# Will this change to a Trainium2 kernel pass its check?

The kernel runs 3 model parts in a row (ditl, mixerb, mamba370) on the 8 cores of one Trainium2 chip. It is written with Tile and Bass and kept as a source tree under src/, which a build step joins into one file. The check builds it, runs it in the instruction-level simulator with the race detector on, and compares the outputs with a reference. The source before the change passes.

## The change

~~~diff
--- a/src/common/layout.py
+++ b/src/common/layout.py
@@ -11,7 +11,7 @@
         Buf("average_rows", (P,), F32, first, last),
         Buf("average4", (P,), F32, first, last),
         Buf("average3", (P,), F32, first, last),
-        Buf("own_sums", (2, P), F32, first, last),
+        Buf("own_sums", (2, P), BF16, first, last),
     ]
 class Layout:
     def __init__(self, k):
--- a/src/mamba370/config.py
+++ b/src/mamba370/config.py
@@ -7,8 +7,8 @@
 INNER = 2048
 TAPS = 4
 EPS = 1e-5
-Z, V, PG, DT = slice(0, 256), slice(256, 512), slice(512, 768), slice(768, 772)
-WIDTH = 772
+Z, V, PG = slice(0, 256), slice(256, 512), slice(512, 768)
+WIDTH = 768
 SHARDS = {
     "mamba370_w_z": (None, ALL),
     "mamba370_w_dt": (None, ALL),
--- a/src/mamba370/in_proj.py
+++ b/src/mamba370/in_proj.py
@@ -1,12 +1,12 @@
 from src.common.pe import accumulate
 from src.common.types import ACT, ALU, BF16, P
-from src.mamba370.config import DT, HEADS, PG, TAPS, UNIQUE, V, Z
+from src.mamba370.config import HEADS, PG, TAPS, UNIQUE, V, Z
 def tile_of(cols, i):
     return slice(cols.start + i * P, cols.start + (i + 1) * P)
 def steps_product(k):
-    hT, w, bank = k.sb["mamba_hT"], k.sb["mamba_w_eff"], k.ps.take((2, HEADS))
+    hT, w, bank = k.sb["mamba_hT"], k.sb["mamba_w_dt"], k.ps.take((2, HEADS))
     for t in range(2):
-        accumulate(k, bank[:, t, :], ((hT[:, c, t * P : (t + 1) * P], w[:, c, DT]) for c in range(UNIQUE)))
+        accumulate(k, bank[:, t, :], ((hT[:, c, t * P : (t + 1) * P], w[:, :, c]) for c in range(UNIQUE)))
     return bank
 def steps(k, bank, stats):
     nc, sb = k.nc, k.sb
--- a/src/mamba370/out_proj.py
+++ b/src/mamba370/out_proj.py
@@ -12,7 +12,7 @@
 def send_squares(k):
     nc, sq, bank, out = k.nc, k.sb["mamba_squares"], k.ps.take((2,)), k.sb["mamba_sq_out"]
     for t in range(2):
-        accumulate(k, bank[:, t : t + 1], ((sq[:, i, t * P : (t + 1) * P], k.const.ones32[:, :1]) for i in range(2)))
+        accumulate(k, bank[:, t : t + 1], ((sq[:, i, t * P : (t + 1) * P], k.const.ones[:, :1]) for i in range(2)))
     nc.scalar.copy(out[:], bank[:])
     k.link.scatter(k.sb["mamba_sq_in"][:], out[:], "R (S t) f -> S (R t) f", t=OWN)
 def finish(k):
@@ -20,8 +20,11 @@
     y = sb["mamba_y_in"][:].rearrange("p s i r -> p (s i) r")
     weights = [sb[f"mamba_w_o{c // 4}"][:, c % 4 : c % 4 + 1, :] for c in range(tiles)]
     rows, first, rstd, sums = [y[:, c, :] for c in range(tiles)], tiles * 3 // 4, k.small(1, "own_rstd"), k.ps.take((1,))
+    parts, steps = sb["mamba_sq_in"], k.sb["mamba_sq_steps"]
+    nc.vector.tensor_copy(steps[:, 0, :], parts[:])
+    nc.vector.tensor_tensor(steps[:, 1, :], parts[:], steps[:, 0, :], ALU.subtract)
     bank = project(k, rows[:first], weights, open=True)
-    accumulate(k, sums[:], ((k.lay.own_sums[:, g, :], sb["mamba_sq_in"][:, g : g + 1]) for g in range(2)))
+    accumulate(k, sums[:], ((k.lay.own_sums[:, g, :], steps[:, i, g : g + 1]) for i in range(2) for g in range(2)))
     project(k, rows[first:], weights[first:], bank)
     rsqrt(k, rstd[:], sums[:], EPS, scale=0.25 / INNER)
     nc.vector.scalar_tensor_tensor(sb["mamba_own"][:], bank[:], rstd[:], sb["mamba_res"][:], ALU.mult, ALU.add)
--- a/src/mamba370/plan.py
+++ b/src/mamba370/plan.py
@@ -15,6 +15,7 @@
         Buf("mamba_w_eff", (UNIQUE, WIDTH), BF16, "mixerb_channel1", "mamba_ssd"),
         *(Buf(f"mamba_w_o{i}", (4, D), BF16, first, "mamba_out") for i, first in enumerate(W_O_FROM)),
         Buf("mamba_dt_rows", (P * HEADS,), BF16, "mixerb_channel0", "mixerb_channel1"),
+        Buf("mamba_w_dt", (HEADS, UNIQUE), BF16, "mixerb_token1", "mamba_in"),
         Buf("mamba_rows", (HEADS,), BF16, always, "mamba_in"),
         Buf("mamba_per_head", (3, HEADS), F32, start, "mamba_ssd"),
         Buf("mamba_skip", (2, P), BF16, start, "mamba_ssd"),
@@ -29,9 +30,10 @@
         Buf("mamba_actT", (4, 256), BF16, "mamba_in", "mamba_ssd"),
         *(Buf(f"mamba_{n}", (2, 256), BF16, "mamba_in", "mamba_out") for n in ("gate", "gate_gained")),
         Buf("mamba_y_plain", (2, 256), BF16, "mamba_out", "mamba_out"),
-        Buf("mamba_squares", (2, 256), F32, "mamba_out", "mamba_out"),
+        Buf("mamba_squares", (2, 256), BF16, "mamba_out", "mamba_out"),
         Buf("mamba_sq_out", (2,), F32, "mamba_out", "end"),
         Buf("mamba_sq_in", (2,), F32, always, "end"),
+        Buf("mamba_sq_steps", (2, 2), BF16, "mamba_out", "mamba_out"),
         Buf("mamba_dt", (2, HEADS), F32, "mamba_in", "mamba_ssd"),
         Buf("mamba_adt", (2, 2, HEADS), BF16, "mamba_in", "mamba_ssd"),
         Buf("mamba_negrun", (2, HEADS), F32, "mamba_in", "mamba_ssd"),
--- a/src/mamba370/weights.py
+++ b/src/mamba370/weights.py
@@ -1,19 +1,24 @@
 from src.common.pe import pick, transpose
 from src.common.types import ACT, ALU, BF16, P
-from src.mamba370.config import DT, HEAD, HEADS, TAPS, TILES, UNIQUE
-def step_columns(k):
-    bank, rows = k.ps.take((HEADS, TILES), BF16), k.sb["mamba_dt_rows"][:TILES, :].rearrange("c (p h) -> c h p", h=HEADS)
+from src.mamba370.config import HEAD, HEADS, TAPS, TILES, UNIQUE
+def step_columns(k, cols):
+    nc, bank, dt = k.nc, k.ps.take((HEADS, TILES), BF16), k.sb["mamba_w_dt"]
+    rows = k.sb["mamba_dt_rows"][:TILES, :].rearrange("c (p h) -> c h p", h=HEADS)
     for h in range(HEADS):
         transpose(k, bank[:, h, :], rows[:, h, :])
-    k.nc.vector.tensor_copy(k.sb["mamba_w"][:, :, DT], bank[:].rearrange("p h c -> p c h"))
-def fold_gain(k, cols):
-    nc, w, eff, g = k.nc, k.sb["mamba_w"], k.sb["mamba_w_eff"], cols["g_a"]
-    for c in range(TILES - UNIQUE):
-        r = UNIQUE + c
-        nc.vector.tensor_scalar(eff[:, c, :], w[:, c, :], g[:, c : c + 1], None, ALU.mult)
-        nc.vector.scalar_tensor_tensor(eff[:, c, :], w[:, r, :], g[:, r : r + 1], eff[:, c, :], ALU.mult, ALU.add)
+    gain = cols["g_a"].unsqueeze(1).to_broadcast([P, HEADS, TILES])
+    gained = k.small(HEADS * TILES, "dt_gained")[:].rearrange("p (h c) -> p h c", c=TILES)
+    nc.vector.tensor_tensor(gained, bank[:], gain, ALU.mult)
+    twice = TILES - UNIQUE
+    nc.gpsimd.tensor_tensor(dt[:, :, :twice], gained[:, :, :twice], gained[:, :, UNIQUE:], ALU.add)
+    nc.gpsimd.tensor_copy(dt[:, :, twice:], gained[:, :, twice:UNIQUE])
+def fold_twice(k, cols, c):
+    nc, w, eff, g, r = k.nc, k.sb["mamba_w"], k.sb["mamba_w_eff"], cols["g_a"], UNIQUE + c
+    nc.vector.tensor_scalar(eff[:, c, :], w[:, c, :], g[:, c : c + 1], None, ALU.mult)
+    nc.vector.scalar_tensor_tensor(eff[:, c, :], w[:, r, :], g[:, r : r + 1], eff[:, c, :], ALU.mult, ALU.add)
+def fold_once(k, cols):
     for c in range(TILES - UNIQUE, UNIQUE):
-        nc.scalar.activation(eff[:, c, :], w[:, c, :], ACT.Copy, scale=g[:, c : c + 1])
+        k.nc.scalar.activation(k.sb["mamba_w_eff"][:, c, :], k.sb["mamba_w"][:, c, :], ACT.Copy, scale=cols["g_a"][:, c : c + 1])
 def taps(k):
     rows, cols, bank = k.sb["mamba_tap_rows"], k.sb["mamba_tap_cols"], k.ps.take((4, TAPS), BF16)
     for i in range(4):
--- a/src/mixerb/channel.py
+++ b/src/mixerb/channel.py
@@ -13,7 +13,7 @@
     w, gain = k.sb[f"mixerb_w_c{b}up"], cols[f"g_c{b}"]
     for c in range(TILES):
         k.nc.vector.tensor_scalar(w[:, c, :], w[:, c, :], gain[:, c : c + 1], None, ALU.mult)
-def norm(k, b, banks):
+def norm(k, b, banks, aside):
     nc, sb = k.nc, k.sb
     x1, xhat, hT = sb[f"mixerb_x1{b}"], sb[f"mixerb_xhat{b}"], sb[f"mixerb_hT{b}"]
     mv, less, rstd = moments(k, [bank[:] for bank in banks]), k.small(1, "less"), k.small(1, "rstd")
@@ -24,6 +24,7 @@
     shift(k, "a", xhat[:, PARTS[1]], banks[1][:], less[:])
     wide = k.scratch.tile([P, P], F32, name="rstd_diagonal", tag="rstd_diagonal", bufs=2)
     nc.gpsimd.tensor_scalar(wide[:], k.const.ident32[:], rstd[:], None, ALU.mult)
+    aside()
     n = TILES // 2
     for lo, engine in ((0, "v"), (n, "a")):
         bank = k.ps.take((n, P), BF16)
@@ -34,7 +35,7 @@
     bank = k.ps.take((P,))
     nc.tensor.matmul(bank[:], lhsT=k.const.ones32[:], rhs=wide[:], start=True, stop=True)
     copy(k, "a", sb[f"mixerb_rstd{b}"][:], bank[:])
-def mlp_part(k, b):
+def mlp_part(k, b, aside=None):
     nc, sb, n = k.nc, k.sb, HIDDEN // P
     x1, hT, out, rstd = sb[f"mixerb_x1{b}"], sb[f"mixerb_hT{b}"], sb[f"{ROWS_OUT[b].name}_part0"], sb[f"mixerb_rstd{b}"]
     hid, up, down = [sb[f"mixerb_hid{f}_{b}"] for f in range(n)], sb[f"mixerb_w_c{b}up"], sb[f"mixerb_w_c{b}down"]
@@ -43,6 +44,8 @@
         accumulate(k, bank[:], ((up[:, c, f * P : (f + 1) * P], hT[:, c, :]) for c in range(TILES)))
         nc.vector.tensor_tensor(pre[:], bank[:], rstd[:], ALU.mult)
         nc.scalar.activation(hid[f][:], pre[:], ACT.Gelu_apprx_tanh, bias=sb[f"mixerb_up_bias{b}"][:, f : f + 1])
+    if aside:
+        aside()
     banks = [k.ps.take((384,)) for _ in PARTS]
     for bank, part in zip(banks, PARTS):
         bias = (quarter(k, BIASES.index(f"mixerb_b_c{b}down")), sb["mixerb_bias_rows"][:, part])
--- a/src/schedule.py
+++ b/src/schedule.py
@@ -110,7 +110,6 @@
     ends = {half: proj.Finish(k, half) for half in HALVES}
     ends["crit"].begin()
     qkv.queries(k, cols, "rest", "a")
-    warm(k, 5)
     ends["crit"].product()
     rest.scores(0)
     rest.scores(1)
@@ -123,7 +122,6 @@
     modulation.shift(k, cols)
     warm(k, 3)
     rest.weights(1)
-    warm(k, 2)
     rest.values(0)
     rest.values(1)
     k.stream.feed(mixer.loads(k, 0)[:-1], behind=behind)
@@ -157,39 +155,33 @@
     at("mixerb_token0")
     banks = token.run(k, 0, mixer_rows.all_rows(k, FFN["crit"].name, 768), mixer_rows.row_stats(k, "ditl_stats"), late,
                       (lambda: (k.end.look(), channel.fold_gain(k, 0, late)), k.end.norm, k.end.turn))
-    warm(k, 5)
     k.crit.share_last()
     k.crit.store(HALVES["crit"])
     at("mixerb_channel0")
-    channel.norm(k, 0, banks)
+    channel.norm(k, 0, banks, lambda: warm(k, 5))
     channel.mlp_part(k, 0)
     token.column_sums(k, 1)
     token.spread_gain(k, 1)
     channel.fold_shift(k, 1, late)
     channel.fold_gain(k, 1, late)
     warm(k, 2)
-    mixer_rows.between_blocks(k, lambda: rest.up(0))
-    k.stream.feed(mixer.loads(k, 1)[-1:] + mamba.loads(k) + mamba.out_loads(k)[:1], behind=k.link.gone())
-    rest.up(1, 2)
+    mixer_rows.between_blocks(k, lambda: warm(k, 2))
+    k.stream.feed(mamba.loads(k) + mixer.loads(k, 1)[-1:] + mamba.out_loads(k)[:1], behind=k.link.gone())
+    rest.up(0, 1, 2)
     k.end.residual("v")
     at("mixerb_token1")
     banks = token.run(k, 1, mixer_rows.all_rows(k, "mixerb0", 768), mixer_rows.row_stats(k, "mixerb_stats0"), late)
     weights.blanks(k)
-    rest.up(3)
+    weights.step_columns(k, late)
+    at("mixerb_channel1")
+    channel.norm(k, 1, banks, lambda: (rest.up(3), warm(k, 2)))
+    channel.mlp_part(k, 1, lambda: (weights.fold_twice(k, late, 0), weights.fold_once(k, late)))
+    weights.fold_twice(k, late, 1)
+    rest.down(0, "va")
     warm(k, 2)
-    at("mixerb_channel1")
-    channel.norm(k, 1, banks)
-    channel.mlp_part(k, 1)
-    rest.down(0, "va")
-    warm(k, 3)
-    weights.step_columns(k)
-    weights.fold_gain(k, late)
     mixer_rows.into_mamba(k, lambda: warm(k, 3))
-    rest.send(0)
+    weights.heads(k)
     rest.down(1, "va")
-    rest.send(1)
-    k.stream.feed(mamba.out_loads(k)[1:2], behind=k.link.gone())
-    weights.heads(k)
 def third_layer(k):
     at, rows = k.sb.enter, mixer_rows.all_rows(k, "mixerb1", 768)
     stats = mixer_rows.row_stats(k, "mixerb_stats1")
@@ -199,7 +191,9 @@
     first = in_proj.channels(k, 2)
     mamba_norm.spread(k, stats)
     mamba_norm.store(k, rows)
-    k.stream.feed(mamba.out_loads(k)[2:], behind=k.landed)
+    k.rest.send(0, k.landed)
+    k.rest.send(1, k.landed)
+    k.stream.feed(mamba.out_loads(k)[1:], behind=k.link.gone())
     in_proj.keep(k, 2, first)
     in_proj.keep(k, 3, in_proj.channels(k, 3))
     bank = in_proj.steps_product(k)
@@ -216,7 +210,6 @@
         in_proj.activate(k, i, conv)
     k.rest.begin()
     k.rest.finish()
-    k.rest.share()
     at("mamba_ssd")
     ssd.link(k)
     for h in range(4):
@@ -231,8 +224,9 @@
     for i in range(2):
         ssd.squares(k, i, banks[i])
     out_proj.send_squares(k)
+    k.rest.share()
     k.rest.store(HALVES["rest"])
-    warm(k, 3)
+    warm(k, 9)
     out_proj.finish(k)
     out_proj.store(k)
 
~~~

## Review

The diff moves weights.step_columns, rest.send and rest.share inside src/schedule.py and passes k.landed to rest.send. The question is what stands in order around the hunks from line 165 to the end of the third layer, and which calls surround the moved ones.

~~~text
$ cat -n src/schedule.py | sed -n '165,244p'
165	    channel.mlp_part(k, 0)
166	    token.column_sums(k, 1)
167	    token.spread_gain(k, 1)
168	    channel.fold_shift(k, 1, late)
169	    channel.fold_gain(k, 1, late)
170	    warm(k, 2)
171	    mixer_rows.between_blocks(k, lambda: rest.up(0))
172	    k.stream.feed(mixer.loads(k, 1)[-1:] + mamba.loads(k) + mamba.out_loads(k)[:1], behind=k.link.gone())
173	    rest.up(1, 2)
174	    k.end.residual("v")
175	    at("mixerb_token1")
176	    banks = token.run(k, 1, mixer_rows.all_rows(k, "mixerb0", 768), mixer_rows.row_stats(k, "mixerb_stats0"), late)
177	    weights.blanks(k)
178	    rest.up(3)
179	    warm(k, 2)
180	    at("mixerb_channel1")
181	    channel.norm(k, 1, banks)
182	    channel.mlp_part(k, 1)
183	    rest.down(0, "va")
184	    warm(k, 3)
185	    weights.step_columns(k)
186	    weights.fold_gain(k, late)
187	    mixer_rows.into_mamba(k, lambda: warm(k, 3))
188	    rest.send(0)
189	    rest.down(1, "va")
190	    rest.send(1)
191	    k.stream.feed(mamba.out_loads(k)[1:2], behind=k.link.gone())
192	    weights.heads(k)
193	def third_layer(k):
194	    at, rows = k.sb.enter, mixer_rows.all_rows(k, "mixerb1", 768)
195	    stats = mixer_rows.row_stats(k, "mixerb_stats1")
196	    at("mamba_norm")
197	    mamba_norm.turn(k, rows)
198	    at("mamba_in")
199	    first = in_proj.channels(k, 2)
200	    mamba_norm.spread(k, stats)
201	    mamba_norm.store(k, rows)
202	    k.stream.feed(mamba.out_loads(k)[2:], behind=k.landed)
203	    in_proj.keep(k, 2, first)
204	    in_proj.keep(k, 3, in_proj.channels(k, 3))
205	    bank = in_proj.steps_product(k)
206	    in_proj.steps(k, bank, stats)
207	    for i in (0, 1):
208	        in_proj.keep(k, i, in_proj.channels(k, i))
209	    gates = in_proj.gate_products(k)
210	    for i in range(2):
211	        in_proj.gate(k, i, gates[i], k.late["g_o"])
212	    lower = in_proj.lower_steps(k, in_proj.sums(k))
213	    for i in (2, 3, 0, 1):
214	        conv = in_proj.convolve(k, i)
215	        next(lower, None)
216	        in_proj.activate(k, i, conv)
217	    k.rest.begin()
218	    k.rest.finish()
219	    k.rest.share()
220	    at("mamba_ssd")
221	    ssd.link(k)
222	    for h in range(4):
223	        in_proj.fade(k, h)
224	    ssd.turn_values(k)
225	    for h in range(4):
226	        ssd.weigh(k, h)
227	    out_proj.residual(k, k.sb["mixerb1_own"])
228	    banks = [ssd.mix(k, i) for i in range(2)]
229	    at("mamba_out")
230	    out_proj.send(k)
231	    for i in range(2):
232	        ssd.squares(k, i, banks[i])
233	    out_proj.send_squares(k)
234	    k.rest.store(HALVES["rest"])
235	    warm(k, 3)
236	    out_proj.finish(k)
237	    out_proj.store(k)
~~~

The order from line 165 in the second layer to the end of the third is now printed: line 188 sends rest 0 after into_mamba, and line 202 feeds behind k.landed. The diff passes k.landed to rest.send. The question is where send, landed, gone, share, begin, finish and feed are defined and set over the whole of src/.

~~~text
$ grep -rnE 'landed|gone\(|def (send|share|begin|finish|feed|down|up|scatter|store|gather|spread)\b|behind|\.rest = |class .*(Owner|Rest|Link|Stream)|mamba_w_dt|dt_rows|own_sums|step_columns' src
src/ditl/proj.py:7:def send(k, half, behind=None):
src/ditl/proj.py:9:    k.link.scatter(flat(k.sb[f"ditl_mix_in_{half}"]), flat(k.sb[f"ditl_mix_{half}"]), "R (S t) f -> S (R t) f", behind, t=owner.OWN)
src/ditl/proj.py:14:    def begin(self):
src/ditl/proj.py:22:        k.landed = copy(k, "v", mixT[:].rearrange("p s (g t) -> p s g t", g=2), by_core)
src/ditl/proj.py:39:    def turn(self, behind=None):
src/ditl/proj.py:47:        k.link.gather(every, self.hT[:].rearrange("p i q t -> p (i q t)"), behind=behind)
src/ditl/ffn.py:15:    def up(self, *tiles):
src/ditl/ffn.py:17:    def down(self, g, engines="av"):
src/ditl/ffn.py:25:    def send(self, g, behind=None):
src/ditl/ffn.py:26:        owner.scatter(self.k, FFN[self.half], g, behind)
src/ditl/ffn.py:27:    def begin(self):
src/ditl/ffn.py:29:    def finish(self, aside=None):
src/ditl/ffn.py:39:    def share(self, chunks=None):
src/ditl/ffn.py:43:    def store(self, first, behind=None):
src/ditl/ffn.py:47:        if behind is not None:
src/ditl/ffn.py:48:            hold(self.k, store.ins, behind, "the send before is through")
src/ditl/modulation.py:44:        k.landed = k.nc.vector.reduce_sum(out, parts.rearrange("p r m -> p m r"), axis=AX.X)
src/mixerb/token.py:28:            k.landed = nc.vector.scalar_tensor_tensor(h[:, g, part], x[:, g, part], mean, gain, ALU.subtract, ALU.mult)
src/schedule.py:66:    k.stream.feed(loads, behind=k.link.gone())
src/schedule.py:89:    k.stream.feed(ditl.w_o_loads(k)[1:], behind=k.link.gone())
src/schedule.py:105:    k.stream.feed(ditl.late_loads(k, "w_up", "w_down"), behind=k.link.gone())
src/schedule.py:120:    behind = k.link.last_send
src/schedule.py:129:    k.stream.feed(mixer.loads(k, 0)[:-1], behind=behind)
src/schedule.py:130:    proj.send(k, "rest", behind)
src/schedule.py:151:    k.stream.feed(mixer.loads(k, 1)[:-2] + mixer.loads(k, 0)[-1:] + mixer.loads(k, 1)[-2:-1], behind=k.link.gone())
src/schedule.py:172:    k.stream.feed(mixer.loads(k, 1)[-1:] + mamba.loads(k) + mamba.out_loads(k)[:1], behind=k.link.gone())
src/schedule.py:185:    weights.step_columns(k)
src/schedule.py:191:    k.stream.feed(mamba.out_loads(k)[1:2], behind=k.link.gone())
src/schedule.py:202:    k.stream.feed(mamba.out_loads(k)[2:], behind=k.landed)
src/common/owner.py:26:def scatter(k, rows, tile=0, behind=None):
src/common/owner.py:28:    k.link.scatter(inbox, part, "R (S t) f -> S (R t) f", behind, t=OWN)
src/common/owner.py:36:    k.landed = accumulate(k, bank[:], pairs, start=fresh)
src/common/owner.py:38:def share(k, rows, chunks=None, behind=None):
src/common/owner.py:44:        k.link.gather(inbox[:, b : b + count, :], part, "R (b t) f -> S (R t) b f", behind, t=OWN)
src/common/stream.py:7:class Stream:
src/common/stream.py:14:    def feed(self, loads, queue=None, behind=None):
src/common/stream.py:23:            if behind is not None:
src/common/stream.py:24:                hold(self.k, section, behind, "the send before is through")
src/common/mlp.py:3:def up(k, hid, hT, w, bias, tiles, sources, split=0):
src/common/mlp.py:12:def down(k, jobs, reads, touched):
(70 lines in all)
~~~

The list was cut at 40 of 70 lines, so gone and the mamba370 writers of k.landed are not yet shown; send calls owner.scatter with behind, and owner.py line 28 passes it to k.link.scatter. The question is which tiles owner's scatter, share and reduction use, and in what order.

~~~text
$ cat -n src/common/owner.py | sed -n '1,60p'
1	from typing import NamedTuple
2	from src.common.arena import Buf
3	from src.common.pe import accumulate
4	from src.common.roles import OWN
5	from src.common.types import ALU, BF16, CORES
6	GQ = CORES
7	Q = 4
8	class Rows(NamedTuple):
9	    name: str
10	    width: int
11	    chunk: int
12	    everyone: bool = True
13	    @property
14	    def tiles(self):
15	        return 2 if self.everyone else 1
16	    def columns(self, q):
17	        at = q * self.chunk % self.width
18	        return slice(at, at + self.chunk)
19	def bufs(rows, always, make, sums, last):
20	    n = rows.name
21	    out = [Buf(f"{n}_part{g}", (rows.width,), BF16, make, sums) for g in range(rows.tiles)]
22	    out.append(Buf(f"{n}_parts", (rows.tiles, rows.width), BF16, always, sums))
23	    return out + [Buf(f"{n}_own", (rows.chunk,), BF16, make, last), Buf(f"{n}_rows", (GQ, rows.chunk), BF16, always, last)]
24	def inboxes(rows):
25	    return [f"{rows.name}_parts", f"{rows.name}_rows"]
26	def scatter(k, rows, tile=0, behind=None):
27	    inbox, part = k.sb[f"{rows.name}_parts"][:, tile, :], k.sb[f"{rows.name}_part{tile}"][:]
28	    k.link.scatter(inbox, part, "R (S t) f -> S (R t) f", behind, t=OWN)
29	def summed(k, rows, bank=None):
30	    inbox, fresh = k.sb[f"{rows.name}_parts"], bank is None
31	    bank = k.ps.take((rows.chunk,)) if fresh else bank
32	    if rows.everyone:
33	        pairs = [(k.lay.place_all(g, q), inbox[:, g, rows.columns(q)]) for g in range(2) for q in range(Q)]
34	    else:
35	        pairs = [(k.lay.place_group(q), inbox[:, 0, rows.columns(q)]) for q in range(Q)]
36	    k.landed = accumulate(k, bank[:], pairs, start=fresh)
37	    return bank
38	def share(k, rows, chunks=None, behind=None):
39	    inbox, own = k.sb[f"{rows.name}_rows"], k.sb[f"{rows.name}_own"]
40	    first, count = chunks or (0, GQ)
41	    for g in range(2 if chunks else 1):
42	        b = Q * g + first
43	        part = own[b * OWN : (b + count) * OWN, :]
44	        k.link.gather(inbox[:, b : b + count, :], part, "R (b t) f -> S (R t) b f", behind, t=OWN)
45	def share_stats(k, inbox, stat):
46	    for g in range(2):
47	        b = g * Q * OWN
48	        k.link.gather(inbox[:, g : g + 1, :], stat[b : b + OWN, :], "R (b t) f -> S (R t) b f", t=OWN)
49	def chunk_moments(k, x):
50	    nc, stats, mv = k.nc, k.small(k.nc.vector.BN_STATS_DIM, "own_stats"), k.small(k.nc.vector.BN_AGGR_DIM, "own_moments")
51	    nc.vector.bn_stats(stats[:], x)
52	    nc.vector.bn_aggr(mv[:], stats[:])
53	    nc.vector.scalar_tensor_tensor(mv[:, 1:2], mv[:, 0:1], mv[:, 0:1], mv[:, 1:2], ALU.mult, ALU.add)
54	    return mv
55	def moments(k, x, average, eps, aside=None, mv=None):
56	    nc, bank = k.nc, k.ps.take((2,))
57	    nc.tensor.matmul(bank[:], lhsT=k.const.ones32[:1, :], rhs=k.const.eps[eps], start=True, stop=False)
58	    mv = mv or chunk_moments(k, x)
59	    nc.tensor.matmul(bank[:], lhsT=average[:], rhs=mv[:], start=False, stop=True)
60	    if aside:
~~~

The cut list in src left k.link open: lines 172 and 191 of src/schedule.py call k.link.gone, and owner.py line 28 calls k.link.scatter. The question is which lines of src/common/exchange.py define gone, last_send and the link, and which semaphores they use.

~~~text
$ grep -rnE 'def |last_send|semaphore|\.sem|then_inc|wait_|class ' src/common/exchange.py
4:class Link:
5:    def __init__(self, k, stack, inboxes, sends):
9:        self.free = list(self.cc.sems)
10:    def _send(self, inbox, mine, behind, **how):
15:        self.last_send = self.cc.last_trigger
16:        self.cc.wait_inc(sem, inc, acquire=[inbox])
17:    def gone(self):
19:    def arrived(self, name):
22:    def gather(self, inbox, mine, pattern="R p f -> S p R f", behind=None, **sizes):
24:    def scatter(self, inbox, mine, pattern="R p S f -> S p R f", behind=None, **sizes):
~~~

The grep put Link at lines 4 to 24 of src/common/exchange.py, with a free list of semaphores and last_send; owner.py line 36 sets k.landed at the summed product. The question is how many semaphores each send takes and what gone names.

~~~text
$ cat -n src/common/exchange.py | sed -n '1,26p'
1	from src.common.order import hold
2	from src.common.types import BF16, CORES
3	EVERYONE = [list(range(CORES))]
4	class Link:
5	    def __init__(self, k, stack, inboxes, sends):
6	        self.k = k
7	        tiles = [k.sb[name][:] for name in inboxes]
8	        self.cc = stack.enter_context(k.tc.collective(replica_groups=EVERYONE, sems=sends, shared_outs=tiles))
9	        self.free = list(self.cc.sems)
10	    def _send(self, inbox, mine, behind, **how):
11	        sem = self.free.pop(0)
12	        inc = self.cc.remote_dma_broadcast_einops(inbox, mine, remote_sem=sem, **how)
13	        if behind is not None:
14	            hold(self.k, self.cc.last_trigger.ins, behind, "the exchange before has landed")
15	        self.last_send = self.cc.last_trigger
16	        self.cc.wait_inc(sem, inc, acquire=[inbox])
17	    def gone(self):
18	        return self.k.nc.gpsimd.memset(self.k.small(1, "gone", BF16)[:], 0.0)
19	    def arrived(self, name):
20	        k = self.k
21	        return k.nc.gpsimd.tensor_copy(k.small(1, "arrived", BF16)[:], k.sb[name][:].rearrange("p a b c d -> p (a b c d)")[:, :1])
22	    def gather(self, inbox, mine, pattern="R p f -> S p R f", behind=None, **sizes):
23	        self._send(inbox, mine, behind, repeat=pattern, sizes=sizes or None)
24	    def scatter(self, inbox, mine, pattern="R p S f -> S p R f", behind=None, **sizes):
25	        self._send(inbox, mine, behind, rearrange=pattern, sizes=sizes or None)
~~~

Exchange lines 11 to 16 give each send its own semaphore from the free list and name it in cc.wait_inc with the inbox in acquire; gone is a gpsimd memset. The diff reorders loads at the feeds of lines 172, 191 and 202. The question is how Stream.feed orders loads on its queue and what behind holds.

~~~text
$ cat -n src/common/stream.py | sed -n '1,40p'
1	from src.common.order import hold
2	from src.common.types import P
3	RING = 14
4	LOADED = 16
5	def tiled(tensor):
6	    return tensor.rearrange("(n p) m -> p n m", p=P)
7	class Stream:
8	    def __init__(self, k):
9	        self.k, self.at = k, 0
10	        self.ring = [k.tc.alloc_semaphore(f"stream{i}") for i in range(RING)]
11	    def _turn(self):
12	        self.at += 1
13	        return self.ring[(self.at - 1) % RING]
14	    def feed(self, loads, queue=None, behind=None):
15	        queue = queue or self.k.nc.sync
16	        for name, src in loads:
17	            tile, done, sem = self.k.sb[name], {}, self._turn()
18	            parts = src if isinstance(src, list) else [(tile[:], src)]
19	            with self.k.tc.tile_critical(queue.engine, name=f"load_{name}", done=done) as section:
20	                for out, view in parts:
21	                    queue.dma_start(out=out, in_=view).then_inc(sem, LOADED)
22	                done[sem, LOADED * len(parts)] = [tile[:]]
23	            if behind is not None:
24	                hold(self.k, section, behind, "the send before is through")
~~~

Stream lines 10 to 24 give 14 ring semaphores reused in load order, the sync queue where no other is passed, and each section held after behind where one is given; line 202's k.landed writer is still unread. Open hazards: lifetimes of rest.up(3), dt_rows and the owner rows, ring reuse, queue blocking. The question is which spans and landed writers are set.

~~~text
$ grep -rnE 'k\.landed = |def (small|enter|loads|out_loads|late_loads|all_rows|into_mamba|between_blocks|hold)\b|W_O_FROM =|ones(32)? =|Buf\(.*(hid|w_up|w_down|w_c|mamba_w|dt_rows|ffn|rows|mamba_squares|_hT|x1)|owner\.bufs|inboxes\(|own_sums' src
src/ditl/proj.py:22:        k.landed = copy(k, "v", mixT[:].rearrange("p s (g t) -> p s g t", g=2), by_core)
src/ditl/plan.py:13:        *(Buf(f"ditl_x{i}", (D,), BF16, start, "ditl_ffn") for i in range(4)),
src/ditl/plan.py:19:        Buf("ditl_up_shift", (TILES,), BF16, "ditl_attn", "ditl_ffn"),
src/ditl/plan.py:20:        Buf("ditl_mod_rows", (P,), BF16, "ditl_attn", "ditl_proj"),
src/ditl/plan.py:30:        Buf("ditl_bias_rows", (P,), BF16, start, LAST),
src/ditl/plan.py:33:        Buf("ditl_hT", (TILES, ROWS), BF16, "ditl_norm", "ditl_proj"),
src/ditl/plan.py:38:        *(Buf(f"ditl_w_o{i}", (TILES // 2, D), BF16, start, "ditl_ffn") for i in range(2)),
src/ditl/plan.py:39:        Buf("ditl_w_up", (TILES, HIDDEN), BF16, start, "mixerb_channel1"),
src/ditl/plan.py:40:        Buf("ditl_w_down", (HIDDEN // P, D), BF16, start, "mixerb_channel1"),
src/ditl/plan.py:46:            Buf(f"ditl_mix_{half}", (2, P), BF16, "ditl_attn", "ditl_ffn"),
src/ditl/plan.py:47:            Buf(f"ditl_mixT_{half}", (CORES, OWNED), BF16, "ditl_proj", "ditl_ffn"),
src/ditl/plan.py:48:            Buf(f"ditl_mix_in_{half}", (2, P), BF16, start, "ditl_ffn"),
src/ditl/plan.py:49:            Buf(f"ditl_x1_{half}", (256,), F32, "ditl_attn", LAST),
src/ditl/plan.py:53:            *(Buf(f"ditl_hid{f}_{half}", (256,), BF16, "ditl_ffn", LAST) for f in range(HIDDEN // P)),
src/ditl/plan.py:54:            Buf(f"ditl_x1_sums_{half}", (256,), F32, "ditl_ffn", LAST),
src/ditl/plan.py:55:            *owner.bufs(FFN[half], start, "ditl_ffn", *{"crit": ("ditl_ffn", "mixerb_channel1"), "rest": (LAST, LAST)}[half]),
src/ditl/plan.py:57:    return one + [Buf("ditl_stat", (2,), F32, "ditl_ffn", "end"), Buf("ditl_stats", (2, 2), F32, start, "end")]
src/ditl/plan.py:60:    INBOXES += [f"ditl_mix_in_{h}", f"ditl_h1T_all_{h}", *owner.inboxes(FFN[h])]
src/ditl/plan.py:83:def late_loads(k, *names):
src/ditl/modulation.py:44:        k.landed = k.nc.vector.reduce_sum(out, parts.rearrange("p r m -> p m r"), axis=AX.X)
src/mixerb/rows.py:8:def between_blocks(k, aside):
src/mixerb/rows.py:15:def into_mamba(k, aside):
src/mixerb/rows.py:26:def all_rows(k, name, width):
src/mixerb/plan.py:13:    out = [Buf("mixerb_bias_rows", (D,), BF16, always, STAGES[-1])]
src/mixerb/plan.py:24:            Buf(f"mixerb_token_hid{b}", (TOKEN_HIDDEN // P, D), BF16, token, token),
src/mixerb/plan.py:25:            Buf(f"mixerb_x1{b}", (D,), F32, token, channel),
src/mixerb/plan.py:27:            Buf(f"mixerb_hT{b}", (TILES, P), BF16, channel, channel),
src/mixerb/plan.py:28:            *(Buf(f"mixerb_hid{f}_{b}", (P,), BF16, channel, channel) for f in range(HIDDEN // P)),
src/mixerb/plan.py:29:            Buf(f"mixerb_w_c{b}up", (TILES, HIDDEN), BF16, start, channel),
src/mixerb/plan.py:30:            Buf(f"mixerb_w_c{b}down", (HIDDEN // P, D), BF16, start, channel),
src/mixerb/plan.py:33:            *owner.bufs(ROWS_OUT[b], always, channel, channel, ("mixerb_token1", "mamba_out")[b]),
src/mixerb/plan.py:38:INBOXES = [name for b in range(BLOCKS) for name in (*owner.inboxes(ROWS_OUT[b]), f"mixerb_stats{b}")]
src/mixerb/plan.py:42:def loads(k, b):
src/mixerb/token.py:28:            k.landed = nc.vector.scalar_tensor_tensor(h[:, g, part], x[:, g, part], mean, gain, ALU.subtract, ALU.mult)
src/common/owner.py:21:    out = [Buf(f"{n}_part{g}", (rows.width,), BF16, make, sums) for g in range(rows.tiles)]
src/common/owner.py:22:    out.append(Buf(f"{n}_parts", (rows.tiles, rows.width), BF16, always, sums))
src/common/owner.py:23:    return out + [Buf(f"{n}_own", (rows.chunk,), BF16, make, last), Buf(f"{n}_rows", (GQ, rows.chunk), BF16, always, last)]
src/common/owner.py:24:def inboxes(rows):
src/common/owner.py:36:    k.landed = accumulate(k, bank[:], pairs, start=fresh)
src/common/arena.py:51:    def enter(self, stage):
(62 lines in all)
~~~

Spans show ditl_w_up and ditl_w_down last to mixerb_channel1, so up(3) and down there stay inside; hid and rest owner tiles last to LAST. Landed writers in mamba370 were cut off. From the diff's hunk in the Mamba plan, the question is the spans of mamba_w, mamba_dt_rows, inboxes, and the order and number of its loads.

~~~text
$ cat -n src/mamba370/plan.py | sed -n '1,80p'
1	from concourse import bass
2	from src.common.arena import Buf
3	from src.common.columns import rows_of
4	from src.common.project import OWNED
5	from src.common.project import WIDTH as WIDTH_OUT
6	from src.common.stream import tiled
7	from src.common.types import BF16, CORES, F32, P
8	from src.mamba370.config import CHANNELS, D, HEADS, INNER, PG, TAPS, TILES, UNIQUE, V, WIDTH, Z
9	STAGES = ["mamba_norm", "mamba_in", "mamba_ssd", "mamba_out"]
10	W_O_FROM = ["mixerb_channel0", "mixerb_channel1", "mamba_in", "mamba_in"]
11	ROW_VECTORS = ["dt_bias", "a_log", "skip"]
12	def bufs(always, start):
13	    return [
14	        Buf("mamba_w", (TILES, WIDTH), BF16, "mixerb_channel0", "mixerb_channel1"),
15	        Buf("mamba_w_eff", (UNIQUE, WIDTH), BF16, "mixerb_channel1", "mamba_ssd"),
16	        *(Buf(f"mamba_w_o{i}", (4, D), BF16, first, "mamba_out") for i, first in enumerate(W_O_FROM)),
17	        Buf("mamba_dt_rows", (P * HEADS,), BF16, "mixerb_channel0", "mixerb_channel1"),
18	        Buf("mamba_rows", (HEADS,), BF16, always, "mamba_in"),
19	        Buf("mamba_per_head", (3, HEADS), F32, start, "mamba_ssd"),
20	        Buf("mamba_skip", (2, P), BF16, start, "mamba_ssd"),
21	        Buf("mamba_tap_rows", (2 * CHANNELS,), BF16, always, "mamba_in"),
22	        Buf("mamba_tap_cols", (4, TAPS), F32, start, "mamba_in"),
23	        Buf("mamba_taps", (4 * TAPS, P), BF16, start, "mamba_ssd"),
24	        Buf("mamba_rms", (256,), F32, "mamba_in", "mamba_ssd"),
25	        Buf("mamba_rms_diag", (2, P), F32, "mamba_in", "mamba_in"),
26	        Buf("mamba_gate_in", (2, 256), F32, "mamba_in", "mamba_in"),
27	        Buf("mamba_hT", (UNIQUE, 256), BF16, "mamba_norm", "mamba_ssd"),
28	        Buf("mamba_uT", (4, 260), BF16, start, "mamba_ssd"),
29	        Buf("mamba_actT", (4, 256), BF16, "mamba_in", "mamba_ssd"),
30	        *(Buf(f"mamba_{n}", (2, 256), BF16, "mamba_in", "mamba_out") for n in ("gate", "gate_gained")),
31	        Buf("mamba_y_plain", (2, 256), BF16, "mamba_out", "mamba_out"),
32	        Buf("mamba_squares", (2, 256), F32, "mamba_out", "mamba_out"),
33	        Buf("mamba_sq_out", (2,), F32, "mamba_out", "end"),
34	        Buf("mamba_sq_in", (2,), F32, always, "end"),
35	        Buf("mamba_dt", (2, HEADS), F32, "mamba_in", "mamba_ssd"),
36	        Buf("mamba_adt", (2, 2, HEADS), BF16, "mamba_in", "mamba_ssd"),
37	        Buf("mamba_negrun", (2, HEADS), F32, "mamba_in", "mamba_ssd"),
38	        Buf("mamba_run", (384,), BF16, start, "mamba_ssd"),
39	        Buf("mamba_run_left", (384,), F32, "mamba_in", "mamba_ssd"),
40	        Buf("mamba_v", (2, HEADS, P), BF16, start, "mamba_ssd"),
41	        Buf("mamba_fade", (HEADS, 384), BF16, "mamba_in", "mamba_ssd"),
42	        Buf("mamba_link", (384,), BF16, "mamba_ssd", "mamba_ssd"),
43	        Buf("mamba_mixw", (HEADS, 384), BF16, "mamba_ssd", "mamba_ssd"),
44	        Buf("mamba_y", (CORES, 2, OWNED), BF16, "mamba_ssd", "mamba_out"),
45	        Buf("mamba_y_in", (CORES, 2, OWNED), BF16, always, "end"),
46	        Buf("mamba_res", (WIDTH_OUT,), BF16, "mamba_norm", "mamba_out"),
47	        Buf("mamba_own", (WIDTH_OUT,), BF16, "mamba_out", "end"),
48	        Buf("mamba_all", (CORES, WIDTH_OUT), BF16, always, "end"),
49	    ]
50	INBOXES = ["mamba_y_in", "mamba_sq_in", "mamba_all"]
51	def vectors(k):
52	    return {n: rows_of(k.ins[f"mamba370_{n}"]) for n in ("g_a", "g_o")}
53	def tap_loads(k):
54	    rows, taps = k.sb["mamba_tap_rows"], k.ins["mamba370_taps"]
55	    own = bass.ds(k.mine * CHANNELS, CHANNELS)
56	    return [("mamba_tap_rows", [(rows[:TAPS, :CHANNELS], taps[:, own]), (rows[:TAPS, CHANNELS:], taps[:, INNER:])])]
57	def loads(k):
58	    w, u = k.sb["mamba_w"], k.ins["mamba370_w_u"]
59	    own = bass.ds(k.mine * CHANNELS, CHANNELS)
60	    parts = [(V, u[:, own]), (Z, k.ins["mamba370_w_z"]), (PG, u[:, INNER:])]
61	    dt, rows = k.ins["mamba370_w_dt"].rearrange("(c p) h -> c (p h)", p=P), k.sb["mamba_dt_rows"][:TILES, :]
62	    return [("mamba_dt_rows", [(rows, dt)]), ("mamba_w", [(w[:, :, cols], tiled(src)) for cols, src in parts])]
63	def out_loads(k):
64	    w = tiled(k.ins["mamba370_w_o"])
65	    return [(f"mamba_w_o{i}", w[:, 4 * i : 4 * i + 4, :]) for i in range(4)]
~~~

The plan printed mamba_dt_rows and mamba_w, two loads ahead of the channel weights now, with only four output-weight loads after; so no ring slot of the moved loads comes round again within the printed feeds. From mamba_norm.store and k.landed in the third layer hunk, the question is what src/mamba370/norm_in.py sets and reads there.

~~~text
$ cat -n src/mamba370/norm_in.py | sed -n '1,45p'
1	from src.common.evac import copy
2	from src.common.pe import transpose
3	from src.common.types import ALU, BF16, P
4	from src.mamba370.config import UNIQUE
5	def turn(k, x):
6	    hT = k.sb["mamba_hT"]
7	    for c in range(0, UNIQUE, 2):
8	        bank = k.ps.take((2, 256), BF16)
9	        for i in range(2):
10	            for t in range(2):
11	                transpose(k, bank[:, i, t * P : (t + 1) * P], x[:, t, (c + i) * P : (c + i + 1) * P])
12	        copy(k, "vav"[c // 2], hT[:, c : c + 2, :], bank[:])
13	def store(k, x):
14	    k.nc.sync.dma_start(out=k.outs[1].rearrange("(t p) f -> p t f", p=P), in_=x)
15	def spread(k, stats):
16	    nc, bank, wide = k.nc, k.ps.take((2, P)), k.sb["mamba_rms_diag"]
17	    for t in range(2):
18	        k.landed = nc.gpsimd.tensor_scalar(wide[:, t, :], k.const.ident32[:], stats[:, t, 1:2], None, ALU.mult)
19	    for t in range(2):
20	        nc.tensor.matmul(bank[:, t, :], lhsT=k.const.ones32[:], rhs=wide[:, t, :], start=True, stop=True)
21	    copy(k, "a", k.sb["mamba_rms"][:], bank[:].rearrange("p t r -> p (t r)"))
~~~

norm_in line 18 sets k.landed to a gpsimd tensor_scalar over the exchanged statistics, on the engine that also runs the memset of gone, so the sends are held by it and not by a later load. From the first hunk, the question is how src/common/layout.py fills own_sums and which values BF16 must hold.

~~~text
$ cat -n src/common/layout.py | sed -n '1,75p'
1	from src.common.arena import Buf
2	from src.common.owner import GQ, OWN, Q
3	from src.common.types import ALU, AX, BF16, CORES, F32, P
4	STEP = P + OWN
5	def bufs(first, last):
6	    return [
7	        Buf("lay_all", (GQ * STEP,), BF16, first, last),
8	        Buf("lay_group", (Q * STEP + P,), BF16, first, last),
9	        Buf("to_sums", (P,), BF16, first, last),
10	        Buf("from_sums", (P,), BF16, first, last),
11	        Buf("average_rows", (P,), F32, first, last),
12	        Buf("average4", (P,), F32, first, last),
13	        Buf("average3", (P,), F32, first, last),
14	        Buf("own_sums", (2, P), F32, first, last),
15	    ]
16	class Layout:
17	    def __init__(self, k):
18	        nc, sb = k.nc, k.sb
19	        self.all, self.group, self.to_sums, self.from_sums = sb["lay_all"], sb["lay_group"], sb["to_sums"], sb["from_sums"]
20	        self.average4, self.average3, self.average_rows = sb["average4"], sb["average3"], sb["average_rows"]
21	        for t in (self.all, self.group):
22	            nc.gpsimd.memset(t[:], 0.0)
23	        ident = k.const.ident[:]
24	        self.k = k
25	        same = self.same = k.scratch.tile([P, 3, OWN], BF16, name="same", tag="same", bufs=1)
26	        nc.vector.reduce_max(same[:, 0, :], ident.rearrange("p (r t) -> p t r", r=CORES), axis=AX.X)
27	        for g in range(2):
28	            half = ident[:, g * P // 2 : (g + 1) * P // 2].rearrange("p (r t) -> p t r", t=OWN)
29	            nc.vector.reduce_max(same[:, 1 + g, :], half, axis=AX.X)
30	        row = self.row = k.scratch.tile([P, P // Q], BF16, name="row", tag="row", bufs=1)
31	        nc.vector.reduce_max(row[:], ident.rearrange("p (q r) -> p r q", q=Q), axis=AX.X)
32	        last = self.last = k.small(1, "last")
33	        nc.vector.reduce_max(last[:], ident.rearrange("p (g c) -> p g c", g=2)[:, :, 3 * OWN :], axis=AX.XY)
34	    def fill(self):
35	        k, nc, same, row, last = self.k, self.k.nc, self.same, self.row, self.last
36	        ident = k.const.ident[:]
37	        spread = lambda i, n: same[:, i : i + 1, :].to_broadcast([P, n, OWN])
38	        nc.gpsimd.tensor_copy(self.all[:].rearrange("p (b c) -> p b c", c=STEP)[:, :, :OWN], spread(0, GQ))
39	        for g in range(2):
40	            at = g * P // 2
41	            blocks = self.group[:, at : at + Q * STEP].rearrange("p (b c) -> p b c", c=STEP)
42	            nc.gpsimd.tensor_copy(blocks[:, :, :OWN], spread(1 + g, Q))
43	            half = slice(at, at + P // 2)
44	            nc.gpsimd.tensor_scalar(self.average4[:, half].rearrange("p (q t) -> p q t", t=OWN), spread(1 + g, Q), 0.25, None, ALU.mult)
45	            nc.gpsimd.tensor_copy(self.to_sums[:, half], ident.rearrange("p (q g t) -> p g q t", g=2, t=OWN)[:, g])
46	            nc.gpsimd.tensor_copy(self.from_sums[:].rearrange("p (q g t) -> p g q t", g=2, t=OWN)[:, g], ident[:, half])
47	        self.own_sums = k.sb["own_sums"]
48	        nc.gpsimd.memset(self.own_sums[:], 0.0)
49	        for g in range(2):
50	            nc.gpsimd.tensor_copy(self.own_sums[:, g, :].rearrange("p (q g t) -> p g q t", g=2, t=OWN)[:, g], spread(0, Q))
51	        wide = row[:].unsqueeze(1).to_broadcast([P, Q, P // Q])
52	        nc.gpsimd.tensor_scalar(self.average_rows[:].rearrange("p (q r) -> p q r", q=Q), wide, 0.25, None, ALU.mult)
53	        third = k.small(1, "third")
54	        nc.gpsimd.tensor_scalar(third[:], last[:], -4.0 / 3.0, 4.0 / 3.0, ALU.mult, ALU.add)
55	        nc.gpsimd.tensor_scalar(self.average3[:], self.average4[:], third[:], None, ALU.mult)
56	    def place_all(self, g, q):
57	        b = Q * g + q
58	        return self.all[:, b * P : (b + 1) * P]
59	    def place_group(self, q):
60	        return self.group[:, q * P : (q + 1) * P]
~~~

Layout lines 48 to 50 fill own_sums from a BF16 tile made from the identity with reduce_max, so only the dtype of own_sums changes there. From rest.up(3), moved past the entry of mixerb_channel1, the question is which spans src/ditl/plan.py gives the tiles of the rest half, and what LAST is.

~~~text
$ cat -n src/ditl/plan.py | sed -n '1,64p'
1	from src.common import owner
2	from src.common.arena import Buf
3	from src.common.columns import bufs as column_bufs
4	from src.common.columns import rows_of
5	from src.common.stream import tiled
6	from src.common.types import BF16, CORES, F32, P
7	from src.ditl.config import D, FFN, HALVES, HEAD, HEADS, HIDDEN, MODS, ROWS, TILES
8	STAGES = ["ditl_mod", "ditl_norm", "ditl_qkv", "ditl_attn", "ditl_proj", "ditl_ffn"]
9	LAST = "mamba_out"
10	OWNED = 2 * owner.OWN
11	def bufs(start):
12	    one = [
13	        *(Buf(f"ditl_x{i}", (D,), BF16, start, "ditl_ffn") for i in range(4)),
14	        Buf("ditl_xhat", (4, D), BF16, "ditl_norm", "ditl_norm"),
15	        Buf("ditl_cond", (P,), BF16, start, "ditl_mod"),
16	        Buf("ditl_w_mod0", (MODS[0] * P,), BF16, start, "ditl_norm"),
17	        Buf("ditl_w_mod1", (MODS[1] * P,), BF16, start, "ditl_attn"),
18	        Buf("ditl_b_mod0", (MODS[0] * P,), BF16, start, "ditl_norm"),
19	        Buf("ditl_up_shift", (TILES,), BF16, "ditl_attn", "ditl_ffn"),
20	        Buf("ditl_mod_rows", (P,), BF16, "ditl_attn", "ditl_proj"),
21	        *column_bufs("ditl", 39, start, "ditl_norm", LAST),
22	        Buf("ditl_act", (1,), BF16, "ditl_mod", "ditl_attn"),
23	        *(Buf(f"ditl_mod_part{i}", (n,), F32, "ditl_mod", "ditl_attn") for i, n in enumerate(MODS)),
24	        Buf("ditl_mod_out", (P,), F32, "ditl_mod", "ditl_attn"),
25	        *(Buf(f"ditl_mod{i}", (CORES, n), F32, start, "ditl_attn") for i, n in enumerate((MODS[0], P))),
26	        Buf("ditl_norm0", (MODS[0],), F32, "ditl_norm", "ditl_norm"),
27	        Buf("ditl_gain1", (TILES,), F32, "ditl_attn", LAST),
28	        Buf("ditl_select", (2, 2, P), BF16, start, LAST),
29	        *(Buf(f"ditl_gate_{n}", (256,), F32, "ditl_attn", LAST) for n in ("att", "ff")),
30	        Buf("ditl_bias_rows", (P,), BF16, start, LAST),
31	        Buf("ditl_up_bias", (HIDDEN // P,), F32, "ditl_attn", LAST),
32	        *(Buf(f"ditl_w_{n}", (TILES, P), BF16, start, {"q": "ditl_proj"}.get(n, "ditl_attn")) for n in "qkv"),
33	        Buf("ditl_hT", (TILES, ROWS), BF16, "ditl_norm", "ditl_proj"),
34	        Buf("ditl_qT", (HEADS, ROWS), BF16, start, "ditl_proj"),
35	        Buf("ditl_kT", (ROWS,), BF16, "ditl_qkv", "ditl_proj"),
36	        Buf("ditl_b_v", (P,), F32, "ditl_norm", "ditl_proj"),
37	        Buf("ditl_v", (HEADS, 4, HEAD + 2), BF16, start, "ditl_proj"),
38	        *(Buf(f"ditl_w_o{i}", (TILES // 2, D), BF16, start, "ditl_ffn") for i in range(2)),
39	        Buf("ditl_w_up", (TILES, HIDDEN), BF16, start, "mixerb_channel1"),
40	        Buf("ditl_w_down", (HIDDEN // P, D), BF16, start, "mixerb_channel1"),
41	    ]
42	    read = {"crit": "ditl_ffn", "rest": "mixerb_channel1"}
43	    for half in HALVES:
44	        one += [
45	            Buf(f"ditl_pT_{half}", (HEADS, 4, 256), BF16, "ditl_attn", "ditl_proj"),
46	            Buf(f"ditl_mix_{half}", (2, P), BF16, "ditl_attn", "ditl_ffn"),
47	            Buf(f"ditl_mixT_{half}", (CORES, OWNED), BF16, "ditl_proj", "ditl_ffn"),
48	            Buf(f"ditl_mix_in_{half}", (2, P), BF16, start, "ditl_ffn"),
49	            Buf(f"ditl_x1_{half}", (256,), F32, "ditl_attn", LAST),
50	            Buf(f"ditl_xhat1_{half}", (256,), BF16, "ditl_proj", LAST),
51	            Buf(f"ditl_h1T_{half}", (2, TILES // 2, OWNED), BF16, "ditl_proj", LAST),
52	            Buf(f"ditl_h1T_all_{half}", (CORES, 2, TILES // 2, OWNED), BF16, start, read[half]),
53	            *(Buf(f"ditl_hid{f}_{half}", (256,), BF16, "ditl_ffn", LAST) for f in range(HIDDEN // P)),
54	            Buf(f"ditl_x1_sums_{half}", (256,), F32, "ditl_ffn", LAST),
55	            *owner.bufs(FFN[half], start, "ditl_ffn", *{"crit": ("ditl_ffn", "mixerb_channel1"), "rest": (LAST, LAST)}[half]),
56	        ]
57	    return one + [Buf("ditl_stat", (2,), F32, "ditl_ffn", "end"), Buf("ditl_stats", (2, 2), F32, start, "end")]
58	INBOXES = ["ditl_mod0", "ditl_mod1", "ditl_stats"]
59	for h in HALVES:
60	    INBOXES += [f"ditl_mix_in_{h}", f"ditl_h1T_all_{h}", *owner.inboxes(FFN[h])]
61	def vectors(k):
62	    ins = k.ins
63	    return {
64	        "b_q": rows_of(ins["ditl_b_q"]),
~~~

The ditl plan ends ditl_w_up, ditl_w_down and the rest h1T_all at mixerb_channel1, and the rest owner tiles at LAST, mamba_out, covering the moved up, send and share. The diff adds the small tile dt_gained, reads k.const.ones in place of ones32 for the squares, and keeps a PSUM take in the step columns. The question is where small, take, ones and the squares writers are set.

~~~text
$ grep -rnE 'def (small|take|warm|hold|accumulate)\b|ones(32)?\b.*(=|tile)|mamba_squares|tile_pool|psum|def tile|return .*scratch\.tile|SBUF|BANKS|sends=|Link\(|own_sums|mamba_sq|UNIQUE =|TILES =|\.remaining|dt_rows' src
src/ditl/config.py:4:ROWS, D, TILES = 512, 1024, 1024 // P
src/ditl/modulation.py:9:    nc.tensor.matmul(bank[:], lhsT=k.sb["ditl_cond"][:1, :], rhs=k.const.ones[:1, :1], start=True, stop=True)
src/ditl/modulation.py:23:    k.nc.tensor.matmul(bank[:, TILES:], lhsT=k.const.ones[:1, :], rhs=eighth[:1, :TILES], start=True, stop=False)
src/main.py:7:def tile_stack_ditl_mixerb_mamba370_kernel(tc, ins, outs):
src/mixerb/config.py:4:ROWS, D, TILES = 256, 768, 768 // P
src/mixerb/channel.py:35:    nc.tensor.matmul(bank[:], lhsT=k.const.ones32[:], rhs=wide[:], start=True, stop=True)
src/schedule.py:31:        k.link = Link(k, stack, [*ditl.INBOXES, *mixer.INBOXES, *mamba.INBOXES], SENDS)
src/common/owner.py:14:    def tiles(self):
src/common/owner.py:57:    nc.tensor.matmul(bank[:], lhsT=k.const.ones32[:1, :], rhs=k.const.eps[eps], start=True, stop=False)
src/common/banks.py:8:    def take(self, shape, dtype=F32):
src/common/stream.py:5:def tiled(tensor):
src/common/order.py:4:def hold(k, inst, behind, reason):
src/common/order.py:9:    def take(self, n):
src/common/consts.py:24:        self.ident32, self.ident, self.ones32, self.ones = sb["ident32"], sb["ident"], sb["ones32"], sb["ones"]
src/common/consts.py:39:        nc.gpsimd.affine_select(out=self.ident32[:], in_=self.ones32[:], fill=0.0, **on)
src/common/consts.py:60:        nc.gpsimd.affine_select(out=low[:], in_=self.ones32[:], fill=0.0, **keep)
src/common/layout.py:14:        Buf("own_sums", (2, P), F32, first, last),
src/common/layout.py:47:        self.own_sums = k.sb["own_sums"]
src/common/layout.py:48:        nc.gpsimd.memset(self.own_sums[:], 0.0)
src/common/layout.py:50:            nc.gpsimd.tensor_copy(self.own_sums[:, g, :].rearrange("p (q g t) -> p g q t", g=2, t=OWN)[:, g], spread(0, Q))
src/common/pe.py:2:def accumulate(k, out, pairs, start=True, stop=True):
src/common/pe.py:8:def warm(k, n):
src/common/softmax.py:11:    return k.scratch.tile([P, 2, P], BF16, name="less", tag="less", bufs=4)
src/common/kernel.py:10:        self.ps = Banks(stack.enter_context(tc.psum_pool(name="banks", bufs=1)))
src/common/kernel.py:20:    def small(self, n, tag, dtype=F32, bufs=4):
src/common/kernel.py:21:        return self.scratch.tile([P, n], dtype, name=tag, tag=tag, bufs=bufs)
src/mamba370/in_proj.py:4:def tile_of(cols, i):
src/mamba370/config.py:3:ROWS, D, TILES = 256, 1024, 1024 // P
src/mamba370/config.py:4:UNIQUE = 768 // P
src/mamba370/norm_in.py:20:        nc.tensor.matmul(bank[:, t, :], lhsT=k.const.ones32[:], rhs=wide[:, t, :], start=True, stop=True)
src/mamba370/plan.py:17:        Buf("mamba_dt_rows", (P * HEADS,), BF16, "mixerb_channel0", "mixerb_channel1"),
src/mamba370/plan.py:32:        Buf("mamba_squares", (2, 256), F32, "mamba_out", "mamba_out"),
src/mamba370/plan.py:33:        Buf("mamba_sq_out", (2,), F32, "mamba_out", "end"),
src/mamba370/plan.py:34:        Buf("mamba_sq_in", (2,), F32, always, "end"),
src/mamba370/plan.py:50:INBOXES = ["mamba_y_in", "mamba_sq_in", "mamba_all"]
src/mamba370/plan.py:61:    dt, rows = k.ins["mamba370_w_dt"].rearrange("(c p) h -> c (p h)", p=P), k.sb["mamba_dt_rows"][:TILES, :]
src/mamba370/plan.py:62:    return [("mamba_dt_rows", [(rows, dt)]), ("mamba_w", [(w[:, :, cols], tiled(src)) for cols, src in parts])]
src/mamba370/weights.py:5:    bank, rows = k.ps.take((HEADS, TILES), BF16), k.sb["mamba_dt_rows"][:TILES, :].rearrange("c (p h) -> c h p", h=HEADS)
src/mamba370/ssd.py:38:    k.nc.scalar.activation(k.sb["mamba_squares"][:, i, :], y, ACT.Square)
src/mamba370/out_proj.py:13:    nc, sq, bank, out = k.nc, k.sb["mamba_squares"], k.ps.take((2,)), k.sb["mamba_sq_out"]
(42 lines in all)
~~~

kernel.py lines 20 and 21 put dt_gained in scratch with four buffers, 32 F32 each; the grep named a BF16-usable ones but printed no dtype, and ssd.py line 38 writes squares by activation. Arena placement, PSUM rotation in src/common/banks.py and older ring occupants were not opened. The question is whether the changed kernel passes the check.

## Verdict

1. The change moves rest.up, the step columns, rest.send and rest.share, swaps load order, makes the squares BF16, and splits the received F32 sums mamba_sq_in into two BF16 parts in mamba_sq_steps.
2. Lifetimes: ditl_w_up and the rest h1T_all last to mixerb_channel1 (ditl plan 39, 42, 52), covering up(3). The rest owner tiles last to mamba_out (9, 55), covering send and share. mamba_dt_rows covers token1 (Mamba plan 17). Lifetimes are closed.
3. Exchanges: each send pops its own semaphore and acquires its inbox (exchange 11-16), so another order mixes no counts. k.landed is the gpsimd tensor_scalar of norm_in 18, ahead of both sends in the program; it needs the statistics, not the rest sends. These lines show no cycle.
4. Ring: the feed of line 172 puts two Mamba loads ahead of the last mixer load; its slot moves by two of 14 (stream 3-13), behind the same gone. Four output loads follow, so the moved slots are not reused by the printed feeds. The older occupants were not read: open, likely consumed before gone.
5. Values: own_sums copies a BF16 tile reduced from the identity (layout 23-26, 50), so BF16 loses nothing. The residual part holds what the first BF16 copy of the F32 sum loses, so the pair likely keeps most of its precision; BF16 squares likely add small error.
6. Memory: dt_gained takes 32 x 4 x 4 = 512 bytes; own_sums frees 2 x 128 x 2 = 512. Placement and PSUM rotation were not opened: open, likely harmless. This weighs most; passes remains likelier.

Forecast: passes.

## The check

~~~text
tile_stack_ditl_mixerb_mamba370.py: 41 modules, 1726 lines
Relative error of output 0 in the simulator: 2.434e-03
Relative error of output 1 in the simulator: 4.931e-03
Relative error of output 2 in the simulator: 6.431e-03
1 passed
~~~

## What the pass rests on

The check passed, so the open points on placement and ring occupants did not fire; a pass does not show why. rest.up(3) now runs after the entry of mixerb_channel1, covered by the span of ditl_h1T_all_rest (ditl plan 42, 52). The question is what src/common/arena.py does at enter with tiles past their last stage.

~~~text
$ cat -n src/common/arena.py | sed -n '1,75p'
1	from typing import NamedTuple
2	from src.common.types import P, SIZE
3	ROOM = 192 * 1024
4	class Buf(NamedTuple):
5	    name: str
6	    shape: tuple
7	    dtype: object
8	    first: str
9	    last: str
10	    @property
11	    def bytes(self):
12	        n = SIZE[self.dtype]
13	        for d in self.shape:
14	            n *= d
15	        return -(-n // 64) * 64
16	def first_fit(bufs, span, spaced):
17	    placed, at = [], {}
18	    for b in sorted(bufs, key=lambda b: (span[b.name][0] - span[b.name][1], span[b.name][0], -b.bytes)):
19	        lo, hi = span[b.name]
20	        assert lo <= hi, b
21	        for rest, limit in ((1, spaced), (0, ROOM)):
22	            near = [o for o in placed if span[o.name][0] <= hi + rest and lo - rest <= span[o.name][1]]
23	            spot = 0
24	            for start, end in sorted((at[o.name], at[o.name] + o.bytes) for o in near):
25	                if spot + b.bytes <= start:
26	                    break
27	                spot = max(spot, end)
28	            if spot + b.bytes <= limit:
29	                break
30	        at[b.name] = spot
31	        placed.append(b)
32	    return at
33	def pack(bufs, stages):
34	    when = {s: i for i, s in enumerate(stages)}
35	    span = {b.name: (when[b.first], when[b.last]) for b in bufs}
36	    for spaced in range(ROOM, -1, -4096):
37	        at = first_fit(bufs, span, spaced)
38	        top = max(at[b.name] + b.bytes for b in bufs)
39	        if top <= ROOM:
40	            return at
41	    raise AssertionError(f"the plan needs {top} bytes of a partition")
42	class Arena:
43	    def __init__(self, pool, bufs, stages):
44	        self.pool = pool
45	        self.bufs = {b.name: b for b in bufs}
46	        assert len(self.bufs) == len(bufs), "two buffers share a name"
47	        self.at = pack(bufs, stages)
48	        self.tiles = {}
49	        self.when = {s: i for i, s in enumerate(stages)}
50	        self.now = 0
51	    def enter(self, stage):
52	        assert self.when[stage] >= self.now, f"{stage} comes too late"
53	        self.now = self.when[stage]
54	    def __getitem__(self, name):
55	        b = self.bufs[name]
56	        assert self.when[b.first] <= self.now <= self.when[b.last], f"{name} is not planned for stage {self.now}"
57	        if name not in self.tiles:
58	            self.tiles[name] = self.pool.tile([P, *b.shape], b.dtype, name=name, tag=name, offset=self.at[name])
59	        return self.tiles[name]
~~~

Arena line 56 asserts the stage at each lookup through k.sb, while a tile kept in a variable is not looked up again. So a span that ends before the moved rest.up(3) meets this assertion there if rest.up looks the tile up at the time of the call. The question is what src/ditl/ffn.py looks up, and when, in up, down, share and store.

~~~text
$ cat -n src/ditl/ffn.py | sed -n '1,60p'
1	from src.common import mlp, owner, project
2	from src.common.evac import copy
3	from src.common.order import hold
4	from src.common.types import ALU, P
5	from src.ditl import modulation
6	from src.ditl.config import FFN, HIDDEN, TILES
7	COLUMNS = (slice(0, 512), slice(512, 1024))
8	class Mlp:
9	    def __init__(self, k, half):
10	        self.k, self.half = k, half
11	        self.hid = [k.sb[f"ditl_hid{f}_{half}"] for f in range(HIDDEN // P)]
12	        self.source = k.sb[f"ditl_h1T_all_{half}"]
13	        rows = self.source[:].rearrange("p r i q (g t) -> p i q g r t", g=2)
14	        self.hT = [(2 * q + i, rows[:, i, q]) for i in range(2) for q in range(TILES // 2)]
15	    def up(self, *tiles):
16	        mlp.up(self.k, self.hid, self.hT, self.k.sb["ditl_w_up"], self.k.sb["ditl_up_bias"], tiles, [self.source])
17	    def down(self, g, engines="av"):
18	        k, out = self.k, self.k.sb[f"{FFN[self.half].name}_part{g}"]
19	        hid = [h[:, g * P : (g + 1) * P] for h in self.hid]
20	        w, jobs = k.sb["ditl_w_down"], []
21	        for engine, part in zip(engines, COLUMNS):
22	            empty = lambda bank, engine=engine, part=part: copy(k, engine, out[:, part], bank[:])
23	            jobs.append(mlp.down_job(w, hid, part, {"a": k.nc.scalar, "v": k.nc.vector}[engine], empty))
24	        mlp.down(k, jobs, [w, *self.hid], [out])
25	    def send(self, g, behind=None):
26	        owner.scatter(self.k, FFN[self.half], g, behind)
27	    def begin(self):
28	        self.bank = project.begin(self.k, modulation.bias_pairs(self.k, "ff"))
29	    def finish(self, aside=None):
30	        k, nc = self.k, self.k.nc
31	        bank, gated = owner.summed(k, FFN[self.half], self.bank), k.small(256, "gated", bufs=2)
32	        if aside:
33	            aside()
34	        nc.vector.tensor_tensor(gated[:], bank[:], k.sb["ditl_gate_ff"][:], ALU.mult)
35	        own = k.sb[f"{FFN[self.half].name}_own"]
36	        last = nc.vector if self.half == "crit" else nc.gpsimd
37	        last.tensor_tensor(own[:], k.sb[f"ditl_x1_sums_{self.half}"][:], gated[:], ALU.add)
38	        return own
39	    def share(self, chunks=None):
40	        owner.share(self.k, FFN[self.half], chunks)
41	    def share_last(self):
42	        owner.share(self.k, FFN[self.half], (3, 1))
43	    def store(self, first, behind=None):
44	        dst = self.k.outs[0][first : first + 256, :].rearrange("(g p) f -> p g f", p=P)
45	        rows = self.k.sb[f"{FFN[self.half].name}_rows"][:].rearrange("p (g q) f -> p g (q f)", g=2)
46	        store = self.k.nc.sync.dma_start(out=dst, in_=rows)
47	        if behind is not None:
48	            hold(self.k, store.ins, behind, "the send before is through")
~~~

ffn.py line 16 looks ditl_w_up up at the call, while line 12 keeps the h1T tile from construction. The span of ditl_w_up is therefore one that the moved up(3) meets at arena line 56. The question is whether ending that span one stage earlier, with nothing else changed, makes the build refuse the kernel.

The span of ditl_w_up reaches mixerb_channel1 (src/ditl/plan.py line 39). The change runs rest.up(3) inside channel.norm after that stage is entered, and src/ditl/ffn.py line 16 looks the tile up through k.sb at that moment. With the span ended at mixerb_token1, the plan could place a channel1 tile on its bytes although up(3) still reads the weights; the assertion at src/common/arena.py line 56 should stop the build before any instruction of up(3) exists.

~~~diff
--- a/src/ditl/plan.py
+++ b/src/ditl/plan.py
@@ -36,7 +36,7 @@
         Buf("ditl_b_v", (P,), F32, "ditl_norm", "ditl_proj"),
         Buf("ditl_v", (HEADS, 4, HEAD + 2), BF16, start, "ditl_proj"),
         *(Buf(f"ditl_w_o{i}", (TILES // 2, D), BF16, start, "ditl_ffn") for i in range(2)),
-        Buf("ditl_w_up", (TILES, HIDDEN), BF16, start, "mixerb_channel1"),
+        Buf("ditl_w_up", (TILES, HIDDEN), BF16, start, "mixerb_token1"),
         Buf("ditl_w_down", (HIDDEN // P, D), BF16, start, "mixerb_channel1"),
     ]
     read = {"crit": "ditl_ffn", "rest": "mixerb_channel1"}
~~~

The build should be refused with an AssertionError saying that ditl_w_up is not planned for the stage number of mixerb_channel1, raised from rest.up(3) in the aside of channel.norm, before the simulator runs.

~~~text
tile_stack_ditl_mixerb_mamba370.py: 41 modules, 1726 lines
src/main.py:8: in tile_stack_ditl_mixerb_mamba370_kernel
src/schedule.py:39: in schedule__run
src/schedule.py:177: in schedule__second_layer
src/mixerb/channel.py:27: in mixerb_channel__norm
src/schedule.py:177: in <lambda>
src/ditl/ffn.py:16: in up
src/common/arena.py:56: in __getitem__
E   AssertionError: ditl_w_up is not planned for stage 10
1 failed
~~~

## Why

The changed kernel passes, with relative errors of at most 6.431e-03. One condition of the pass is the span of ditl_w_up, which the change leaves as it was: src/ditl/plan.py line 39 ends it at mixerb_channel1, the stage in which the moved rest.up(3) now runs. src/ditl/ffn.py line 16 looks the tile up at the call, and src/common/arena.py line 56 asserts that the current stage lies in its span. With the span ended at mixerb_token1, the build failed there: "ditl_w_up is not planned for stage 10". That run tests the lookup alone; no run isolates the moved rest.send and rest.share, the load order or the BF16 squares. In these runs, rest.up(3) built while the planned span of ditl_w_up included the stage entered, and failed when the span ended one stage before it.

Read before the verdict: src/schedule.py:165-244, src/common/owner.py:1-60, src/common/exchange.py:1-26, src/common/stream.py:1-40, src/mamba370/plan.py:1-80, src/mamba370/norm_in.py:1-45, src/common/layout.py:1-75, src/ditl/plan.py:1-64.
